# Will this change to a Trainium2 kernel pass its check?

The kernel runs 4 model parts in a row (falcon, t5enc, olmo, t5dec) on the 8 cores of one Trainium2 chip. It is written with Tile and Bass and kept as a source tree under src/, which a build step joins into one file. The check builds it, runs it in the instruction-level simulator with the race detector on, and compares the outputs with a reference. The source before the change passes.

## The change

~~~diff
--- a/src/common/columns.py
+++ b/src/common/columns.py
@@ -1,5 +1,6 @@
 from src.common import norms
 from src.common.dims import ACT, ALU, BF, CORES, D, F32, GROUP, KT, P
+from src.common.exchange import LANES
 from src.common.proj import COLUMN, accumulate
 FLIGHT = 6.5
 def gather(k, spot, own, squares=None, skip=0):
@@ -10,7 +11,7 @@
         every = k.put("squares", [CORES, n], F32, skip=n * 4)
         outs.append(every[:])
     k.lanes[0] += 1
-    with k.tc.collective(replica_groups=GROUP, shared_outs=outs, sems=len(outs), stream=(k.channel, "columns", k.lanes[0] % 2)) as cc:
+    with k.tc.collective(replica_groups=GROUP, shared_outs=outs, sems=len(outs), stream=(k.channel, "columns", k.lanes[0] % LANES)) as cc:
         inc = cc.remote_dma_broadcast_einops(full[:], own.rearrange("p m t -> p (m t)"), remote_sem=cc.sems[0], repeat="R p f -> S p R f")
         if squares is not None:
             cc.remote_dma_broadcast_einops(every[:], squares, remote_sem=cc.sems[1], repeat="R p f -> S (R p) f")
@@ -22,7 +23,7 @@
     _, count, n = own.shape
     full = k.put(spot, [P, CORES, count * n], BF, skip)
     k.lanes[0] += 1
-    with k.tc.collective(replica_groups=GROUP, shared_outs=[full[:]], sems=1, stream=(k.channel, "columns", k.lanes[0] % 2)) as cc:
+    with k.tc.collective(replica_groups=GROUP, shared_outs=[full[:]], sems=1, stream=(k.channel, "columns", k.lanes[0] % LANES)) as cc:
         inc = cc.remote_dma_broadcast_einops(full[:], own.rearrange("p m t -> p (m t)"), remote_sem=cc.sems[0], repeat="R p f -> S p R f")
         cc.wait_inc(cc.sems[0], inc, acquire=[full[:]])
     return full[:].rearrange("p r (j t) -> p r j t", j=count)
--- a/src/common/exchange.py
+++ b/src/common/exchange.py
@@ -10,7 +10,7 @@
     ht = k.put(spot, [P, CORES, count * BLOCK], BF)
     gather(k, ht, hown, [(lo * BLOCK, min(lo + step, count) * BLOCK) for lo in range(0, count, step)])
     return ht
-LANES = 3
+LANES = 4
 def scatter_rows(k, dst, src):
     k.lanes[0] += 1
     with k.tc.collective(replica_groups=GROUP, shared_outs=[dst], sems=1, stream=(k.channel, k.lanes[0] % LANES)) as cc:
--- a/src/common/flip.py
+++ b/src/common/flip.py
@@ -3,7 +3,7 @@
     rows, size = part.rows, part.size
     hown = k.put("hown", [P, part.count, KT, SHARE], BF, skip=part.first * KT * SHARE * 2)
     source = xn[rows, :].rearrange("r (k p) -> r k p" if natural else "r (p k) -> r k p", k=KT)
-    banks = k.ring(k.banks[2:4])
+    banks = k.ring(k.banks[-2:])
     spread = lambda v, half: v[:, half * 8 : half * 8 + 8].unsqueeze(1).unsqueeze(3).to_broadcast([P, part.count, 8, SHARE])
     for half in range(2):
         flat = banks.next([P, 8, size], BF)
--- a/src/common/partial.py
+++ b/src/common/partial.py
@@ -39,8 +39,10 @@
             if len(self.arriving) > 1:
                 yield from self.adds(banks)
     def finish(self, banks):
+        wait = FLIGHT
         while self.arriving:
-            yield idle(FLIGHT, True)
+            yield idle(wait, True)
+            wait = 3.0
             for _, us, _ in self.adds(banks):
                 yield busy(us, True)
 
--- a/src/common/parts.py
+++ b/src/common/parts.py
@@ -20,6 +20,7 @@
         return [(s, min(2, self.last - s)) for s in range(self.first, self.last, 2)]
 ALL = Part(0, 8)
 FALCON_MAIN, FALCON_TAIL = Part(0, 6), Part(6, 8)
+NEXT_MAIN = FALCON_MAIN
 ENC_MAIN, ENC_TAIL = Part(4, 6), Part(0, 4)
 OLMO, DEC = Part(4, 6), Part(4, 5)
 
--- a/src/common/plan.py
+++ b/src/common/plan.py
@@ -28,8 +28,8 @@
     "yrow": _at((ROWS + 16 * KB, 4, "start o_out")),
     "kc": _all(CROSS, 4 * KB),
     "vc": _all(CROSS + 4 * KB, 4 * KB),
-    "ht": _at((HT, 32, "start f_attn"), (HT, 24, "f_out e_qkv"), (HT, 8, "e_out o_qkv")),
-    "ht2": _at((HT + 24 * KB, 8, "f_out e_in"), (HT + 8 * KB, 16, "e_out o_qkv")),
+    "ht": _at((HT, 24, "start e_attn"), (HT, 8, "e_out o_qkv")),
+    "ht2": _at((HT + 24 * KB, 8, "start e_in"), (HT + 8 * KB, 16, "e_out o_qkv")),
     "xt": _at((HT + 24 * KB, 8, "o_in o_mlp"), (HT + 24 * KB, 8, "d_in d_mlp")),
     "mixf": _at((HT, 8, "o_attn o_out"), (HT, 4, "d_self d_cross")),
     "yf": _at((HT + 8 * KB, 8, "o_out o_mlp"), (HT + 4 * KB, 4, "d_self d_mlp")),
@@ -47,7 +47,7 @@
     "qt": _heads(QKV, QKV + 9 * KB),
     "kt": _heads(QKV + 4 * KB, QKV + 10 * KB),
     "v": _heads(QKV + 8 * KB, QKV + 11 * KB),
-    "vt": _at((QKV + 12 * KB, 4, "f_qkv f_qkv"), (QKV + 12 * KB, 4, "e_qkv e_qkv")),
+    "vt": _at((QKV + 12 * KB, 4, "f_qkv f_out"), (QKV + 12 * KB, 4, "e_qkv e_qkv")),
     "hid": _at((QKV, 12, "f_mlp f_mlp"), (QKV, 4, "e_mlp e_mlp"), (QKV, 4, "o_mlp o_mlp"), (QKV, 4, "d_mlp d_mlp")),
     "hid2": _at((QKV + 12 * KB, 4, "f_mlp e_in"), (QKV + 4 * KB, 5, "e_mlp o_out")),
     "memt": _at((WORK, 16, "start f_qkv")),
@@ -83,6 +83,6 @@
     def __init__(self, scores, probs, mix, proj):
         self.scores, self.probs, self.mix, self.proj = scores, probs, mix, proj
 WIDE = AttentionBanks((0, 2), (4, 5), 6, (7,))
-def narrow(half):
-    return AttentionBanks(half[:1], half[2:3], half[3], half)
+TAIL_HIGH = AttentionBanks((4, 6), (2,), 3, HIGH)
+TAIL_LOW = AttentionBanks((0, 2), (4,), 5, LOW)
 
--- a/src/common/show.py
+++ b/src/common/show.py
@@ -4,7 +4,7 @@
 def steps(k, x, out, blocks, after=None):
     if after:
         yield until(lambda: after.done)
-    flips = k.ring(k.banks[2:4])
+    flips = k.ring(k.banks[-2:])
     for b in blocks:
         rows = k.put("orow", [P, D], BF)
         for half in range(2):
--- a/src/falcon/layer.py
+++ b/src/falcon/layer.py
@@ -1,13 +1,15 @@
-from src.common import norms, publish, residual, rows
+from src.common import flip, norms, publish, residual, rows
 from src.common.attention import Attention
-from src.common.chains import Side, fork, idle, join
+from src.common.chains import Side, busy, fork, idle, join
 from src.common.dims import BF, D, F32, P
+from src.common.exchange import BLOCK, gather_blocks
 from src.common.heads_out import HeadsOut
 from src.common.parts import ALL, FALCON_MAIN, FALCON_TAIL
-from src.common.plan import HIGH, LOW, WIDE, narrow
-from src.common.renew import normed
-from src.falcon import alibi, mlp, qkv
+from src.common.plan import HIGH, LOW, TAIL_HIGH, WIDE
+from src.common.renew import GATHER, NORM, normed
+from src.falcon import alibi, mlp
 from src.falcon import config as c
+from src.falcon.qkv import Qkv
 def inputs(k):
     x = rows.load_own(k, k.ins["falcon_x"])
     vecs = k.vectors.load("falcon", "g_a b_a b_q b_k b_v")
@@ -20,26 +22,27 @@
     k = k.at("f_in", HIGH, "main")
     yield fork(memory)
     yield idle(8.0)
-    ht = yield from normed(k, x, ALL, norms.layer_norm, c.EPS, vecs["g_a"], vecs["b_a"])
+    ht, ht2 = yield from all_normed(k, x, vecs)
     k.consts.more()
     k = k.at("f_qkv", LOW)
     gap = alibi.band(k)
     soon()
-    q, keys, v = yield from qkv.steps(k, ht, vecs)
+    qkv = Qkv(k, vecs)
+    yield from qkv.steps(k, ht, FALCON_MAIN)
     yield join(memory)
     k = k.at("f_attn", LOW)
     mixt, x1 = k.put("mixt", [P, 2, c.TOKENS], BF), k.put("x", [P, D], F32)
     bias = lambda i: lambda n, count: (k.consts.pick[32 * n : 32 * n + 2, i, 0:count], bias_rows[32 * n : 32 * n + 2, :])
     def attention(here, part, banks):
         out = HeadsOut(here, part, mixt, here.stream.use("falcon.w_o"), residual.add_to(here, x, x1), here.ring(banks.proj), bias(0))
-        return out, Attention(here, banks, c.HEAD, q, keys, v, lambda qb: qb + 1, lambda h, qb: alibi.of_block(gap, h, qb), 1.0, out.done)
+        return out, Attention(here, banks, c.HEAD, qkv.q, qkv.keys, qkv.v, lambda qb: qb + 1, lambda h, qb: alibi.of_block(gap, h, qb), 1.0, out.done)
     out, heads = attention(k, FALCON_MAIN, WIDE)
     yield from out.beside(heads.steps(FALCON_MAIN.blocks))
     y = k.shared["y0"] = k.put("yrow", [P, D], BF)
     adds = Side(tail_adds(k, Side(tail_mlp(k, x1, vecs, bias))))
-    before = Side(tail_attention(k, attention, adds))
+    before = Side(tail_attention(k, qkv, ht2, attention, adds))
     yield fork(before)
-    k = k.at("f_out", LOW)
+    k = k.at("f_out", LOW[:2])
     yield from out.rest(k.ring())
     ht = yield from normed(k, x1, FALCON_MAIN, norms.layer_norm, c.EPS, vecs["g_m"], vecs["b_m"])
     yield join(before)
@@ -48,9 +51,21 @@
     partial, banks = yield from mlp.steps(k, ht, FALCON_MAIN, "hid", vecs, residual.add_to(k, x1, y), bias(1), adds)
     yield from partial.finish(banks)
     return y, k.shared["tail mlp"]
-def tail_attention(k, attention, adds):
+def all_normed(k, x, vecs):
+    xn = k.put("xn", [P, D], BF)
+    norms.layer_norm(k, x, xn, ALL.rows, c.EPS)
+    yield idle(NORM, True)
+    hown = flip.rows_to_channels(k, xn, ALL, vecs["g_a"], vecs["b_a"])
+    yield busy(1.5)
+    split = FALCON_MAIN.count * BLOCK
+    ht = gather_blocks(k, "ht", hown[:, 0:split], FALCON_MAIN.count)
+    ht2 = gather_blocks(k, "ht2", hown[:, split:], FALCON_TAIL.count)
+    yield idle(GATHER)
+    return ht, ht2
+def tail_attention(k, qkv, ht, attention, adds):
     k = k.at("f_out", HIGH, "tail")
-    out, heads = attention(k, FALCON_TAIL, narrow(HIGH))
+    yield from qkv.steps(k, ht, FALCON_TAIL)
+    out, heads = attention(k, FALCON_TAIL, TAIL_HIGH)
     yield from heads.steps(FALCON_TAIL.blocks)
     yield from out.flush()
     k.shared["tail"] = out
--- a/src/falcon/qkv.py
+++ b/src/falcon/qkv.py
@@ -1,20 +1,21 @@
 from src.common import flip, proj
 from src.common.dims import ALU, BF, HEADS_DIM, P
-from src.common.parts import ALL
 from src.falcon import config as c
-def steps(k, ht, vecs):
-    q, keys, vt = (k.put(spot, [P, 2, c.TOKENS], BF) for spot in ("qt", "kt", "vt"))
-    v = k.put("v", [P, c.BLOCKS, HEADS_DIM], BF)
-    banks, flips = k.ring(k.banks[0:3]), k.ring(k.banks[3:4])
-    def biased(out, bias, scale, tokens):
-        def done(m, psum):
-            k.dve.tensor_scalar(out=out[:, m, tokens], in0=psum[:], scalar1=bias[:, m : m + 1], scalar2=scale, op0=ALU.add, op1=ALU.mult)
-        return done
-    for chunk in ALL.chunks(4):
-        tokens = ALL.tokens(chunk)
-        for name, out, scale in (("v", vt, 1.0), ("q", q, c.SCALE), ("k", keys, 1.0)):
-            w = k.stream.use("falcon.w_" + name)
-            yield from proj.transposed(k, w, range(2), ht, chunk, biased(out, vecs["b_" + name], scale, tokens), banks)
-        flip.columns_to_rows(k, vt, v, tokens, flips)
-    return q, keys, v
+class Qkv:
+    def __init__(self, k, vecs):
+        self.vecs = vecs
+        self.q, self.keys, self.vt = (k.put(spot, [P, 2, c.TOKENS], BF) for spot in ("qt", "kt", "vt"))
+        self.v = k.put("v", [P, c.BLOCKS, HEADS_DIM], BF)
+    def steps(self, k, ht, part):
+        banks, flips = k.ring(k.banks[:-1]), k.ring(k.banks[-1:])
+        def biased(out, bias, scale, tokens):
+            def done(m, psum):
+                k.dve.tensor_scalar(out=out[:, m, tokens], in0=psum[:], scalar1=bias[:, m : m + 1], scalar2=scale, op0=ALU.add, op1=ALU.mult)
+            return done
+        for chunk in part.chunks(4):
+            tokens = part.tokens(chunk)
+            for name, out, scale in (("v", self.vt, 1.0), ("q", self.q, c.SCALE), ("k", self.keys, 1.0)):
+                w = k.stream.use("falcon.w_" + name)
+                yield from proj.transposed(k, w, range(2), ht, chunk, biased(out, self.vecs["b_" + name], scale, tokens), banks)
+            flip.columns_to_rows(k, self.vt, self.v, tokens, flips)
 
--- a/src/olmo/layer.py
+++ b/src/olmo/layer.py
@@ -3,12 +3,13 @@
 from src.common.chains import Side, busy, fork, idle, join
 from src.common.dims import ACT, ALU, BF, F32, KT, P
 from src.common.parts import OLMO
-from src.common.plan import HIGH, LOW, narrow
+from src.common.plan import HIGH, LOW, AttentionBanks
 from src.common.renew import as_is
 from src.common.wide_glu import WideGlu
 from src.olmo import qkv
 from src.olmo import config as c
 from src.olmo.config import Columns
+MAIN_HIGH = AttentionBanks((4, 5), (6,), 7, ())
 def main(k, x, before, vecs, late):
     k = k.at("o_in", HIGH, "main")
     xt = yield from as_is(k, x, OLMO)
@@ -20,7 +21,7 @@
     mixt = k.put("mixt", [P, 2, c.TOKENS], BF)
     def done(qb, flat):
         k.copy(mixt[:, :, qb * P : (qb + 1) * P], flat[:])
-    heads = Attention(k, narrow(HIGH), c.HEAD, q, keys, v, lambda qb: qb + 1, lambda h, qb: k.consts.causal[:, (1 - qb) * P :], c.SCALE, done)
+    heads = Attention(k, MAIN_HIGH, c.HEAD, q, keys, v, lambda qb: qb + 1, lambda h, qb: k.consts.causal[:, (1 - qb) * P :], c.SCALE, done)
     yield from heads.steps(OLMO.blocks)
     mixed = columns.gather(k, "mixf", mixt[:])
     yield fork(Side(publish.steps(k, x, OLMO, k.outs[1], "y1_main"), True))
--- a/src/t5enc/layer.py
+++ b/src/t5enc/layer.py
@@ -4,11 +4,13 @@
 from src.common.dims import ACT, BF, D, F32, P
 from src.common.heads_out import HeadsOut
 from src.common.parts import ENC_MAIN, ENC_TAIL, FALCON_MAIN
-from src.common.plan import HIGH, LOW, narrow
+from src.common.plan import HIGH, LOW, TAIL_LOW, AttentionBanks
 from src.common.renew import normed
-from src.t5enc import bias, qkv
+from src.t5enc import bias
 from src.t5enc import config as c
+from src.t5enc.qkv import Qkv
 TILES = c.OWN_HIDDEN // P
+MAIN_HIGH = AttentionBanks((4, 0), (6, 2), 7, HIGH)
 def main(k, x, before, flat, vecs, late):
     k = k.at("e_in", HIGH, "main")
     ht = yield from normed(k, x, FALCON_MAIN, norms.rms_norm, c.EPS, vecs["g_a"])
@@ -16,22 +18,24 @@
     k = k.at("e_qkv", HIGH)
     yield fork(Side(publish.steps(k, x, FALCON_MAIN, k.outs[0], "y0_main"), True))
     band = bias.band(k, flat)
-    q, keys, v = yield from qkv.steps(k, ht)
+    qkv = Qkv(k)
+    yield from qkv.keys_and_values(k, ht)
     k = k.at("e_attn", HIGH)
     mixt, x1 = k.put("mixt", [P, 2, c.TOKENS], BF), k.put("x", [P, D], F32)
     def attention(here, part, banks):
         out = HeadsOut(here, part, mixt, here.stream.use("t5enc.w_o"), residual.add_to(here, x, x1), here.ring(banks.proj))
-        return out, Attention(here, banks, c.HEAD, q, keys, v, lambda qb: c.BLOCKS, lambda h, qb: bias.of_block(band, h, qb), 1.0, out.done)
-    out, heads = attention(k, ENC_MAIN, narrow(HIGH))
+        return out, Attention(here, banks, c.HEAD, qkv.q, qkv.keys, qkv.v, lambda qb: c.BLOCKS, lambda h, qb: bias.of_block(band, h, qb), 1.0, out.done)
+    out, heads = attention(k, ENC_MAIN, MAIN_HIGH)
     yield from heads.steps(ENC_MAIN.blocks)
     y = k.shared["y1"] = k.put("yrow", [P, D], BF)
     down = Side(tail_down(k))
     after = Side(tail_mlp(k, x1, vecs, down))
     adds = Side(tail_adds(k, after))
-    before = Side(tail_attention(k, attention, adds))
+    before = Side(tail_attention(k, qkv, ht, attention, adds))
     yield fork(before)
-    k = k.at("e_out", HIGH)
+    k = k.at("e_out", HIGH[2:])
     yield from out.rest(k.ring())
+    yield until(lambda: "tail queries" in k.shared)
     ht = yield from normed(k, x1, ENC_MAIN, norms.rms_norm, c.EPS, vecs["g_m"])
     yield join(before)
     k = k.at("e_mlp", HIGH)
@@ -44,9 +48,11 @@
     return y, (after, down)
 def mlp(k, ht, part, spot, x1, y):
     return glu.Glu(k, ACT.Gelu_apprx_tanh, TILES, ht, part, spot, residual.add_to(k, x1, y), glu.weights(k, "t5enc"))
-def tail_attention(k, attention, adds):
+def tail_attention(k, qkv, ht, attention, adds):
     k = k.at("e_out", LOW, "tail")
-    out, heads = attention(k, ENC_TAIL, narrow(LOW))
+    yield from qkv.project(k, "q", ht, (0, 4), k.ring())
+    k.shared["tail queries"] = True
+    out, heads = attention(k, ENC_TAIL, TAIL_LOW)
     yield from heads.steps(ENC_TAIL.blocks)
     yield from out.flush()
     k.shared["tail"] = out
--- a/src/t5enc/qkv.py
+++ b/src/t5enc/qkv.py
@@ -2,21 +2,22 @@
 from src.common.dims import ALU, BF, HEADS_DIM, P
 from src.common.parts import FALCON_MAIN
 from src.t5enc import config as c
-def steps(k, ht):
-    q, keys, vt = (k.put(spot, [P, 2, c.TOKENS], BF) for spot in ("qt", "kt", "vt"))
-    v = k.put("v", [P, c.BLOCKS, HEADS_DIM], BF)
-    banks, flips = k.ring(k.banks[0:3]), k.ring(k.banks[3:4])
-    def scaled(out, scale, tokens):
+class Qkv:
+    def __init__(self, k):
+        self.q, self.keys, self.vt = (k.put(spot, [P, 2, c.TOKENS], BF) for spot in ("qt", "kt", "vt"))
+        self.v = k.put("v", [P, c.BLOCKS, HEADS_DIM], BF)
+    def project(self, k, name, ht, chunk, banks):
+        out, scale, tokens = {"q": (self.q, c.SCALE), "k": (self.keys, 1.0), "v": (self.vt, 1.0)}[name] + (FALCON_MAIN.tokens(chunk),)
         def done(m, psum):
             if scale == 1.0:
                 k.copy(out[:, m, tokens], psum[:])
             else:
                 k.dve.tensor_scalar(out=out[:, m, tokens], in0=psum[:], scalar1=scale, scalar2=None, op0=ALU.mult)
-        return done
-    for chunk in FALCON_MAIN.chunks(4):
-        tokens = FALCON_MAIN.tokens(chunk)
-        for name, out, scale in (("v", vt, 1.0), ("q", q, c.SCALE), ("k", keys, 1.0)):
-            yield from proj.transposed(k, k.stream.use("t5enc.w_" + name), range(2), ht, chunk, scaled(out, scale, tokens), banks)
-        flip.columns_to_rows(k, vt, v, tokens, flips)
-    return q, keys, v
+        yield from proj.transposed(k, k.stream.use("t5enc.w_" + name), range(2), ht, chunk, done, banks)
+    def keys_and_values(self, k, ht):
+        banks, flips = k.ring(k.banks[:-1]), k.ring(k.banks[-1:])
+        for chunk in FALCON_MAIN.chunks(4):
+            for name in "vk" if chunk[0] == 0 else "vqk":
+                yield from self.project(k, name, ht, chunk, banks)
+            flip.columns_to_rows(k, self.vt, self.v, FALCON_MAIN.tokens(chunk), flips)
 
~~~

## Review

The diff changes the phase spans of "ht", "ht2" and "vt" and the size of "ht" in src/common/plan.py, and replaces the bank sets of narrow. This look starts from those hunks: which offsets and phase spans does the plan give each spot, and which other spots lie on the same bytes while falcon's tail still needs "ht2", "vt" and "qt"?

~~~text
$ cat -n src/common/plan.py | sed -n '1,80p'
1	KB = 1024
2	STAGES = (
3	    "start f_in f_qkv f_attn f_out f_mlp e_in e_qkv e_attn e_out e_mlp "
4	    "o_in o_qkv o_attn o_out o_mlp d_in d_self d_cross d_mlp"
5	).split()
6	CONST, ROWS, CROSS, HT, QKV, WORK, Y, STREAM, TOP = (n * KB for n in (0, 6, 26, 34, 66, 82, 123, 147, 207))
7	def _all(offset, size):
8	    return [(offset, size, "start", "d_mlp")]
9	def _at(*places):
10	    return [(offset, int(size * KB), *when.split()) for offset, size, when in places]
11	def _attn(offset, size):
12	    return _at(*((offset, size, when) for when in ("f_attn f_out", "e_attn e_out", "o_attn o_attn", "d_self d_cross")))
13	def _heads(offset, small):
14	    return _at((offset, 4, "f_qkv f_out"), (offset, 4, "e_qkv e_out"), (small, 1, "o_qkv o_attn"), (small, 1, "d_self d_cross"))
15	SPOTS = {
16	    "ident": _all(CONST, 256),
17	    "sel": _all(CONST + 256, 2048),
18	    "pick": _all(CONST + 2304, 128),
19	    "ones": _all(CONST + 2432, 256),
20	    "causal": _all(CONST + 2688, 512),
21	    "eps": _all(CONST + 3200, 32),
22	    "vecs": _all(CONST + 3232, 992),
23	    "onesf": _all(CONST + 4224, 512),
24	    "stat": _all(CONST + 4736, 1408),
25	    "x": _at((ROWS, 8, "start o_out")),
26	    "xn": _at((ROWS + 8 * KB, 4, "start o_out")),
27	    "hown": _at((ROWS + 12 * KB, 4, "start o_out")),
28	    "yrow": _at((ROWS + 16 * KB, 4, "start o_out")),
29	    "kc": _all(CROSS, 4 * KB),
30	    "vc": _all(CROSS + 4 * KB, 4 * KB),
31	    "ht": _at((HT, 32, "start f_attn"), (HT, 24, "f_out e_qkv"), (HT, 8, "e_out o_qkv")),
32	    "ht2": _at((HT + 24 * KB, 8, "f_out e_in"), (HT + 8 * KB, 16, "e_out o_qkv")),
33	    "xt": _at((HT + 24 * KB, 8, "o_in o_mlp"), (HT + 24 * KB, 8, "d_in d_mlp")),
34	    "mixf": _at((HT, 8, "o_attn o_out"), (HT, 4, "d_self d_cross")),
35	    "yf": _at((HT + 8 * KB, 8, "o_out o_mlp"), (HT + 4 * KB, 4, "d_self d_mlp")),
36	    "x1t": _at((HT + 16 * KB, 8, "o_out d_in")),
37	    "hidf": _at((Y, 24, "o_mlp o_mlp"), (Y, 12, "d_mlp d_mlp")),
38	    "hidf2": _at((HT, 8, "o_mlp o_mlp")),
39	    "squared": _at((QKV + 9 * KB, 4, "o_out o_out"), (ROWS, 4, "o_mlp d_mlp")),
40	    "squares": _at((QKV + 13 * KB, 2, "o_out o_out"), (ROWS + 4 * KB, 2, "o_mlp d_mlp")),
41	    "scale": _at((QKV + 15 * KB, 1, "o_out o_out"), (ROWS + 6 * KB, 1, "o_mlp d_mlp")),
42	    "own": _at((QKV, 1, "o_out o_out"), (ROWS + 8 * KB, 1, "o_mlp d_mlp")),
43	    "own2": _at((ROWS + 9 * KB, 2, "d_in d_mlp")),
44	    "temp": _at((WORK + 24 * KB, 8, "o_out o_out"), (ROWS + 12 * KB, 4, "o_mlp d_in")),
45	    "orow": _at((ROWS + 16 * KB, 4, "d_in d_mlp")),
46	    "h": _at((HT + 8 * KB, 4, "d_in d_mlp")),
47	    "qt": _heads(QKV, QKV + 9 * KB),
48	    "kt": _heads(QKV + 4 * KB, QKV + 10 * KB),
49	    "v": _heads(QKV + 8 * KB, QKV + 11 * KB),
50	    "vt": _at((QKV + 12 * KB, 4, "f_qkv f_qkv"), (QKV + 12 * KB, 4, "e_qkv e_qkv")),
51	    "hid": _at((QKV, 12, "f_mlp f_mlp"), (QKV, 4, "e_mlp e_mlp"), (QKV, 4, "o_mlp o_mlp"), (QKV, 4, "d_mlp d_mlp")),
52	    "hid2": _at((QKV + 12 * KB, 4, "f_mlp e_in"), (QKV + 4 * KB, 5, "e_mlp o_out")),
53	    "memt": _at((WORK, 16, "start f_qkv")),
54	    "memt2": _at((Y, 16, "start f_qkv")),
55	    "mrow": _at((QKV, 16, "start f_in")),
56	    "s": _attn(WORK, 8),
57	    "p": _attn(WORK + 8 * KB, 4),
58	    "pt": _attn(WORK + 12 * KB, 4),
59	    "mix": _attn(WORK + 16 * KB, 1),
60	    "mixt": _at(*((WORK + 20 * KB, 4, when) for when in ("f_attn f_out", "e_attn e_out", "o_attn o_attn", "d_self d_cross"))),
61	    "band": _at((WORK + 24 * KB, 16, "start f_out"), (WORK + 24 * KB, 12, "e_qkv e_out")),
62	    "rope": _at((WORK + 24 * KB, 8, "o_in o_qkv")),
63	    "turned": _at((WORK + 32 * KB, 4, "o_qkv o_qkv")),
64	    "spin": _at((QKV + 12 * KB, 4, "o_qkv o_qkv")),
65	    "junk": _at((QKV, 1, "o_qkv o_qkv")),
66	    "brow": _at((WORK + 40 * KB, 1, "start e_in")),
67	    "gate": _at(*((WORK + 36 * KB, 4, when) for when in ("e_mlp o_out", "o_mlp d_mlp"))),
68	    "ysend": _at((Y + 16 * KB, 8, "start o_out")),
69	    "yrecv": _at((Y, 16, "f_attn o_out")),
70	    "stream": _all(STREAM, TOP - STREAM),
71	    "early": _at((WORK, 24, "f_mlp e_qkv"), (WORK, 24, "e_mlp o_qkv"), (WORK, 24, "o_out d_in")),
72	    "late": _at((WORK + 24 * KB, 8, "f_mlp e_in")),
73	}
74	def check():
75	    at = {s: i for i, s in enumerate(STAGES)}
76	    live = [(name, o, o + n, at[a], at[b]) for name, spots in SPOTS.items() for o, n, a, b in spots]
77	    for i, (name, lo, hi, a, b) in enumerate(live):
78	        assert lo % 32 == 0 and hi <= TOP and a <= b, name
79	        for other, lo2, hi2, a2, b2 in live[:i]:
80	            assert hi <= lo2 or hi2 <= lo or b < a2 or b2 < a, f"{name} and {other} share bytes"
~~~

The plan answers the byte question: "ht2" at HT+24 KB runs to e_in, "qt" and "kt" to f_out or e_out, and "vt" now runs to f_out by the diff. The diff also replaces narrow and stream.use orders. From the names in those hunks: where are banks, scores, probs, streams and lanes set or consumed over src/?

~~~text
$ grep -rnE 'banks\.(scores|probs|mix|proj)|\.banks|lanes|narrow|NEXT_MAIN|LANES|def (at|put|ring|use|next|pair|transposed|gather_blocks|gather)\b|w_q|tail queries' src
src/common/flip.py:6:    banks = k.ring(k.banks[2:4])
src/common/proj.py:20:def transposed(k, w, columns, ht, chunk, done, banks):
src/common/heads_out.py:6:        self.k, self.part, self.mixt, self.banks = k, part, mixt, banks
src/common/heads_out.py:13:            self.running.append(self.rows.groups(self.pairs.pop(0), self.banks))
src/common/heads_out.py:22:                        self.running.append(self.rows.adds(self.banks))
src/common/heads_out.py:29:                yield from self.rows.adds(self.banks)
src/common/heads_out.py:31:        self.banks.places = banks.places
src/common/arena.py:9:    def put(self, stage, spot, shape, dtype, skip=0):
src/common/arena.py:26:    def next(self, shape, dtype):
src/common/stream.py:66:    def use(self, key):
src/common/plan.py:86:def narrow(half):
src/common/columns.py:5:def gather(k, spot, own, squares=None, skip=0):
src/common/columns.py:12:    k.lanes[0] += 1
src/common/columns.py:13:    with k.tc.collective(replica_groups=GROUP, shared_outs=outs, sems=len(outs), stream=(k.channel, "columns", k.lanes[0] % 2)) as cc:
src/common/columns.py:24:    k.lanes[0] += 1
src/common/columns.py:25:    with k.tc.collective(replica_groups=GROUP, shared_outs=[full[:]], sems=1, stream=(k.channel, "columns", k.lanes[0] % 2)) as cc:
src/common/attention.py:8:        self.scores, self.flips, self.mix_bank = k.ring(banks.scores), k.ring(banks.probs), banks.mix
src/common/show.py:7:    flips = k.ring(k.banks[2:4])
src/common/show.py:19:    flat, mine = k.arena.bank(k.banks[2], [P, 2, P], BF), k.put("own", [P, HEADS_DIM], BF, skip=512)
src/common/exchange.py:3:def gather(k, dst, src, pieces):
src/common/exchange.py:9:def gather_blocks(k, spot, hown, count, step=2):
src/common/exchange.py:13:LANES = 3
src/common/exchange.py:15:    k.lanes[0] += 1
src/common/exchange.py:16:    with k.tc.collective(replica_groups=GROUP, shared_outs=[dst], sems=1, stream=(k.channel, k.lanes[0] % LANES)) as cc:
src/common/glu.py:10:        self.hid, self.banks = k.put(spot, [P, tiles, part.count * P], BF), k.ring()
src/common/glu.py:16:                gate, up, opened = self.banks.next([P, n], F32), self.banks.next([P, n], F32), gates.next([P, n], F32)
src/common/glu.py:26:        yield from self.rows.run(self.banks)
src/common/kernel.py:8:        self.arena, self.turns, self.lanes = Arena(sbuf, psum), [0], [0]
src/common/kernel.py:10:        self.stage, self.banks, self.channel = "start", None, None
src/common/kernel.py:13:    def at(self, stage, banks=None, channel=None):
src/common/kernel.py:15:        here.stage, here.banks, here.channel = stage, banks or self.banks, channel or self.channel
src/common/kernel.py:17:    def put(self, spot, shape, dtype, skip=0):
src/common/kernel.py:21:    def ring(self, banks=None):
src/common/kernel.py:22:        return Ring(self.arena.bank, banks or self.banks)
src/t5dec/config.py:11:SHARDS = spec("t5dec", columns="w_q w_k w_v w_o w_cq w_ck w_cv w_co w_gate w_up w_down", vector="g_c g_m")
src/t5dec/config.py:17:    for name in ("w_q", "w_k", "w_v"):
src/t5dec/layer.py:22:    q = yield from heads_of(k, "w_q", h, "qt", c.SCALE)
src/olmo/config.py:10:SHARDS = spec("olmo", columns="w_q w_k w_v w_o w_gate w_up w_down", vector="g_qn g_kn g_a2 g_m2")
src/olmo/config.py:13:    for name in ("w_q", "w_k", "w_v"):
src/olmo/layer.py:6:from src.common.plan import HIGH, LOW, narrow
(60 lines in all)
~~~

The grep showed that src/common/stream.py:66 sets use, src/common/proj.py:20 sets transposed, and lanes is one shared list at src/common/kernel.py:8. The diff moves w_v, w_q and w_k uses into tail sides. From that name: in which order does the stream place weights, when does it release them, and what does use demand?

~~~text
$ cat -n src/common/stream.py | sed -n '1,80p'
1	from src.common import plan
2	from src.common.arena import size_of
3	from src.common.dims import BF, P
4	from src.common.loads import SHORT, burst
5	UNIT = 8 * plan.KB
6	SEMS = 12
7	class Weight:
8	    def __init__(self, cut, per_unit, tiles):
9	        self.cut, self.per_unit, self.tiles = cut, per_unit, tiles
10	    def part(self, kt, lo, hi):
11	        if self.cut == "tiles":
12	            return self.tiles[kt // self.per_unit][:, kt % self.per_unit, lo:hi]
13	        unit = lo // self.per_unit
14	        return self.tiles[unit][:, kt, lo - unit * self.per_unit : hi - unit * self.per_unit]
15	class Stream:
16	    def __init__(self, k, queue):
17	        self.k, self.queue = k, queue
18	        self.room = plan.SPOTS["stream"][0][1]
19	        self.head, self.weights, self.turn = 0, {}, 0
20	        self.sems = [k.tc.alloc_semaphore(f"stream{i}") for i in range(SEMS)]
21	    def send(self, k, loads):
22	        skips = {}
23	        for key, source, cut, spot in loads:
24	            if spot == "rewind":
25	                self.head, spot = 0, "stream"
26	            if len(source.shape) == 4:
27	                self.weights[key] = self._unit(k, source, spot, skips)
28	                continue
29	            _, k_tiles, n = source.shape
30	            count, size = (k_tiles, n) if cut == "tiles" else (n, k_tiles)
31	            per_unit = min(count, UNIT // (size * size_of(BF)))
32	            tiles = []
33	            for lo in range(0, count, per_unit):
34	                hi = min(lo + per_unit, count)
35	                view = source[:, lo:hi, :] if cut == "tiles" else source[:, :, lo:hi]
36	                place = spot(lo // per_unit) if callable(spot) else spot
37	                tiles.append(self._unit(k, view, place, skips))
38	            self.weights[key] = Weight(cut, per_unit, tiles)
39	    def _unit(self, k, source, spot, skips):
40	        shape = list(source.shape)
41	        size = size_of(BF)
42	        for n in shape[1:]:
43	            size *= n
44	        if spot == "stream":
45	            if self.head + size > self.room:
46	                self.head = 0
47	            skip, self.head = self.head, self.head + size
48	        else:
49	            skip = skips.get(spot, 0)
50	            skips[spot] = skip + size
51	        tile = k.put(spot, shape, BF, skip)
52	        if len(shape) == 4:
53	            moves = [(tile[:, :, j, :], source[:, :, j, :]) for j in range(shape[2])]
54	        elif source.ap[1][0] == shape[2] or shape[2] * size_of(BF) <= SHORT:
55	            moves = [(tile[:], source)]
56	        else:
57	            moves = [(tile[:, j, :], source[:, j, :]) for j in range(shape[1])]
58	        self.load(tile, moves)
59	        return tile
60	    def load(self, tile, moves):
61	        sem = self.sems[self.turn % SEMS]
62	        self.turn += 1
63	        burst(self.k, self.queue, sem, [tile], moves)
64	    def has(self, key):
65	        return key in self.weights
66	    def use(self, key):
67	        return self.weights[key]
68	def by_channel(w):
69	    return w[:, :].rearrange("(p k) n -> p k n", p=P)
70	def by_row(w):
71	    return w[:, :].rearrange("(k p) n -> p k n", p=P)
~~~

From the same diff hunks that call stream.use with falcon.w_v and t5enc.w_q: beside the stream class, which lists over src/ name these weights, and which orders of chunks or repeated uses do those lists give?

~~~text
$ grep -rnE 'def (loads|order|uses|pieces|slices|weights|steps|plan|tiles|spec)|LOADS|"w_v|w_o"|Stream\(|TAIL\b|FALCON_TAIL|ENC_TAIL|w_qkv|for name in' src
src/common/parts.py:22:FALCON_MAIN, FALCON_TAIL = Part(0, 6), Part(6, 8)
src/common/parts.py:23:ENC_MAIN, ENC_TAIL = Part(4, 6), Part(0, 4)
src/common/publish.py:4:def steps(k, y, part, out, name, when=None):
src/common/vectors.py:6:        return {name: self._one(f"{layer}_{name}", natural) for name in names.split()}
src/common/attention.py:11:    def steps(self, blocks):
src/common/show.py:4:def steps(k, x, out, blocks, after=None):
src/common/glu.py:27:def weights(k, layer):
src/common/glu.py:28:    return [k.stream.use(f"{layer}.{name}") for name in ("w_gate", "w_up", "w_down")]
src/common/shards.py:5:def spec(prefix, **kinds):
src/common/shards.py:7:    return {f"{prefix}_{name}": splits[kind] for kind, names in kinds.items() for name in names.split()}
src/common/kernel.py:12:        self.stream = Stream(self.at("start"), self.sp)
src/t5dec/config.py:13:    for name in ("w_ck", "w_cv"):
src/t5dec/config.py:15:def loads(ins):
src/t5dec/config.py:17:    for name in ("w_q", "w_k", "w_v"):
src/t5dec/config.py:19:    for name in ("w_o", "w_cq", "w_co", "w_gate", "w_up"):
src/t5dec/layer.py:28:    h = yield from attend(k, "w_o", ONE_BLOCK, q, keys, v, 1, lambda h, qb: k.consts.causal[:, P:], x_own, x1, vecs["g_c"])
src/t5dec/memory.py:13:def steps(k, rows):
src/build.py:189:    for name in ["src.main", *LOADED]:
src/build.py:193:    for name in order:
src/olmo/config.py:11:def loads(ins):
src/olmo/config.py:13:    for name in ("w_q", "w_k", "w_v"):
src/olmo/config.py:15:    yield "w_o", by_row(w("w_o")), "tiles", "stream"
src/olmo/config.py:17:        for name in ("w_gate", "w_up"):
src/olmo/layer.py:32:        yield busy(columns.project(k, k.stream.use("olmo.w_o"), mixed, out[:], m))
src/olmo/qkv.py:14:def steps(k, xt, gain, turns):
src/olmo/qkv.py:18:    for i, name in enumerate(("w_q", "w_k", "w_v")):
src/falcon/config.py:10:def loads(ins):
src/falcon/config.py:12:    for name in ("w_q", "w_k", "w_v"):
src/falcon/config.py:14:    yield "w_o", by_row(w("w_o")), "tiles", "stream"
src/falcon/layer.py:6:from src.common.parts import ALL, FALCON_MAIN, FALCON_TAIL
src/falcon/layer.py:34:        out = HeadsOut(here, part, mixt, here.stream.use("falcon.w_o"), residual.add_to(here, x, x1), here.ring(banks.proj), bias(0))
src/falcon/layer.py:53:    out, heads = attention(k, FALCON_TAIL, narrow(HIGH))
src/falcon/layer.py:54:    yield from heads.steps(FALCON_TAIL.blocks)
src/falcon/layer.py:65:    ht = yield from normed(k, x1, FALCON_TAIL, norms.layer_norm, c.EPS, vecs["g_m"], vecs["b_m"], "ht2")
src/falcon/layer.py:67:    partial, banks = yield from mlp.steps(k, ht, FALCON_TAIL, "hid2", vecs, residual.add_to(k, x1, k.shared["y0"]), bias(1))
src/falcon/layer.py:71:    yield from publish.steps(k, k.shared["y0"], FALCON_TAIL, k.outs[0], "y0_tail")
src/falcon/mlp.py:7:def steps(k, ht, part, spot, vecs, take, bias, first=None):
src/falcon/qkv.py:5:def steps(k, ht, vecs):
src/t5enc/config.py:11:def loads(ins):
src/t5enc/config.py:13:    for name in ("w_q", "w_k", "w_v"):
(49 lines in all)
~~~

The listing of src/common/stream.py showed that lines 44-51 put each weight at the spot its loads name, and that use at line 67 only looks the weight up. src/t5enc/config.py:13 names w_q. The plan gives "early" WORK to WORK+24 KB until e_qkv, while "s" lies at WORK in e_attn. In which spot does w_q lie?

~~~text
$ cat -n src/t5enc/config.py | sed -n '1,34p'
1	from src.common.dims import CORES, HEADS_DIM
2	from src.common.shards import spec
3	from src.common.stream import by_channel, by_row
4	TOKENS, BLOCKS, HEAD, HIDDEN = 768, 6, 64, 5120
5	HEADS = HEADS_DIM // HEAD
6	OWN_HIDDEN = HIDDEN // CORES
7	EPS = 1e-6
8	SCALE = 0.125
9	DISTANCES = 2 * TOKENS - 1
10	SHARDS = spec("t5enc", columns="w_q w_k w_v w_gate w_up", rows="w_o w_down pos_bias")
11	def loads(ins):
12	    w = lambda name: ins["t5enc_" + name]
13	    for name in ("w_q", "w_k", "w_v"):
14	        yield name, by_channel(w(name)), "tiles", "early"
15	    yield "w_o", by_row(w("w_o")), "tiles", "stream"
16	    yield "w_gate", by_channel(w("w_gate")), "tiles", "rewind"
17	    yield "w_up", by_channel(w("w_up")), "tiles", "stream"
18	    yield "w_down", by_row(w("w_down")), "tiles", "stream"
~~~

t5enc w_q lies in "early" (src/t5enc/config.py:13-14), first in the skips, and "s" lies at WORK in e_attn, yet the new tail reads w_q in e_out. Following put and Arena from src/common/arena.py:9: what becomes of an old tile when another is put over its bytes, and how is a later read of it handled?

~~~text
$ cat -n src/common/arena.py | sed -n '1,45p'
1	from src.common import plan
2	class Arena:
3	    def __init__(self, sbuf, psum):
4	        plan.check()
5	        self.sbuf, self.psum, self.count = sbuf, psum, 0
6	    def _name(self, spot):
7	        self.count += 1
8	        return f"{spot}_{self.count}"
9	    def put(self, stage, spot, shape, dtype, skip=0):
10	        at = plan.STAGES.index(stage)
11	        for offset, size, a, b in plan.SPOTS[spot]:
12	            if plan.STAGES.index(a) <= at <= plan.STAGES.index(b):
13	                break
14	        else:
15	            raise ValueError(f"{spot} is not live in {stage}")
16	        columns = size_of(dtype)
17	        for n in shape[1:]:
18	            columns *= n
19	        assert skip + columns <= size, f"{spot}: {shape} at {skip} takes more than {size} bytes"
20	        return self.sbuf.tile(list(shape), dtype, name=self._name(spot), offset=offset + skip)
21	    def bank(self, bank, shape, dtype):
22	        return self.psum.tile(list(shape), dtype, name=self._name("bank"), offset=bank * 2 * plan.KB)
23	class Ring:
24	    def __init__(self, take, places):
25	        self.take, self.places, self.turn = take, places, 0
26	    def next(self, shape, dtype):
27	        place = self.places[self.turn % len(self.places)]
28	        self.turn += 1
29	        return self.take(place, shape, dtype)
30	def size_of(dtype):
31	    return {"float32": 4, "bfloat16": 2, "int32": 4}[str(dtype).split(".")[-1]]
~~~

The same hunk of src/t5enc/layer.py runs MAIN_HIGH attention before the tail is forked. From src/common/attention.py:8, which the bank grep printed: at which lines does attention put "s" and the probability tiles, and of what size and with what skip, so that the bytes of w_q can be compared?

~~~text
$ cat -n src/common/attention.py | sed -n '1,60p'
1	from src.common.chains import busy
2	from src.common.dims import ALU, BANK, BF, F32, HEADS_DIM, P
3	from src.common.softmax import Softmax
4	class Attention:
5	    def __init__(self, k, banks, e, q, keys, v, key_blocks, band, scale, done):
6	        self.k, self.e, self.q, self.keys, self.v, self.key_blocks, self.band, self.scale, self.done = k, e, q, keys, v, key_blocks, band, scale, done
7	        self.soft, self.heads = Softmax(k), HEADS_DIM // e
8	        self.scores, self.flips, self.mix_bank = k.ring(banks.scores), k.ring(banks.probs), banks.mix
9	        self.pts, self.mixes, self.inverses = k.slots("pt", 2048, 2), k.slots("mix", 512, 2), k.slots("stat", 32, 4, 640)
10	        self.shifts, self.probs, self.ready, self.total, self.out, self.mixed = {}, {}, {}, {}, {}, []
11	    def steps(self, blocks):
12	        work = [(qb, h) for qb in blocks for h in range(self.heads)]
13	        for i in range(len(work) + 3):
14	            if i < len(work):
15	                self._score(*work[i])
16	            if 0 < i <= len(work):
17	                self._weigh(*work[i - 1])
18	            while self.mixed:
19	                self._hand_on(self.mixed.pop())
20	            if 1 < i <= len(work) + 1:
21	                self._flip(*work[i - 2])
22	            if i > 2:
23	                self._mix(*work[i - 3])
24	            yield busy(0.2 + 0.19 * self.key_blocks(work[min(i, len(work) - 1)][0]))
25	        self._hand_on(self.mixed.pop())
26	    def _score(self, qb, h):
27	        k, e, n = self.k, self.e, self.key_blocks(qb)
28	        m, row, keys = h * e // P, h * e % P, n * P
29	        s = self.scores.next([P, keys], F32)
30	        for lo in range(0, keys, BANK):
31	            hi = min(lo + BANK, keys)
32	            k.pe.matmul(s[:, lo:hi], lhsT=self.q[row : row + e, m, qb * P : (qb + 1) * P], rhs=self.keys[row : row + e, m, lo:hi], start=True, stop=True)
33	        if h == 0:
34	            self.total[qb] = self.soft.sums(self.heads)
35	        self.shifts[qb, h] = self.soft.shifted(s, keys, self.band(h, qb), self.scale) if self.band else self.soft.plain(s, keys)
36	    def _weigh(self, qb, h):
37	        self.probs[qb, h] = self.soft.exponentials(*self.shifts.pop((qb, h)), self.total[qb][:, h : h + 1])
38	    def _flip(self, qb, h):
39	        k, p, n = self.k, self.probs.pop((qb, h)), self.key_blocks(qb)
40	        flat, pt = self.flips.next([P, n, P], BF), self.pts.next([P, n, P], BF)
41	        for j in range(n):
42	            k.pe.transpose(out=flat[:, j, :], in_=p[:, j * P : (j + 1) * P], identity=k.consts.ident[:])
43	        k.copy(pt[:], flat[:])
44	        self.ready[qb, h] = pt
45	    def _mix(self, qb, h):
46	        k, e, pt, n = self.k, self.e, self.ready.pop((qb, h)), self.key_blocks(qb)
47	        if h == 0:
48	            self.out[qb] = k.arena.bank(self.mix_bank, [P, HEADS_DIM], F32)
49	        out = self.out[qb]
50	        for j in range(n):
51	            k.pe.matmul(out[:, h * e : (h + 1) * e], lhsT=pt[:, j, :], rhs=self.v[:, j, h * e : (h + 1) * e], start=j == 0, stop=j == n - 1)
52	        if h == self.heads - 1:
53	            inverse, mix = self.inverses.next([P, self.heads], F32), self.mixes.next([P, HEADS_DIM], BF)
54	            k.dve.reciprocal(inverse[:], self.total[qb][:])
55	            weigh = inverse[:].unsqueeze(2).to_broadcast([P, self.heads, e])
56	            k.dve.tensor_tensor(out=mix[:].rearrange("p (h e) -> p h e", e=e), in0=out[:].rearrange("p (h e) -> p h e", e=e), in1=weigh, op=ALU.mult)
57	            self.mixed.append((qb, mix))
58	    def _hand_on(self, mixed):
59	        k, (qb, mix) = self.k, mixed
60	        flat = self.flips.next([P, 2, P], BF)
~~~

src/common/arena.py:20 places a tile at a fixed offset without looking at older tiles, and src/common/attention.py puts no "s" itself; lines 7 and 35 send that to Softmax. From that class name: which bytes from WORK does it write for s and p, and does t5enc plain or shifted take them?

~~~text
$ cat -n src/common/softmax.py | sed -n '1,40p'
1	from src.common.dims import ACT, ALU, BF, F32, P
2	from src.common.norms import FREE
3	HUGE = 3.0e38
4	class Softmax:
5	    def __init__(self, k):
6	        self.k = k
7	        self.scores, self.probs = k.slots("s", 4096, 2), k.slots("p", 2048, 2)
8	        self.low, self.total = k.slots("stat", 32, 8, 256), k.slots("stat", 32, 4, 512)
9	    def sums(self, heads):
10	        return self.total.next([P, heads], F32)
11	    def shifted(self, scores, keys, band, scale):
12	        s, low = self.scores.next([P, keys], F32), self.low.next([P, 1], F32)
13	        self.k.dve.tensor_tensor_reduce(out=s[:], in0=scores[:, 0:keys], in1=band, scale=-scale, scalar=HUGE, op0=ALU.add, op1=ALU.min, accum_out=low[:])
14	        return s[:], low, -1.0
15	    def plain(self, scores, keys):
16	        low = self.low.next([P, 1], F32)
17	        self.k.dve.reduce_max(out=low[:], in_=scores[:, 0:keys], axis=FREE, negate=True)
18	        return scores[:, 0:keys], low, 1.0
19	    def exponentials(self, s, low, sign, total):
20	        p = self.probs.next([P, s.shape[-1]], BF)
21	        self.k.act.activation(out=p[:], in_=s, func=ACT.Exp, bias=low[:], scale=sign, accum_out=total)
22	        return p
~~~

The arena rests on sbuf.tile with an explicit offset at src/common/arena.py:20. From that call: which files of the library say what happens when a tile is placed over a live one, and what is done with a read of a tile that was already released or overwritten?

~~~text
$ grep -rnE 'already released|after release|released tile|use.after|stale|overwritten|overlap' lib/concourse
(library or docs, not printed)
~~~

src/common/softmax.py:7 and 12 place two s slots of 4096 bytes from WORK and 13 writes them. Still open is what sbuf.tile with an offset does with an older tile that has a later reader. Which pages in docs state how such tiles are released and ordered?

~~~text
$ grep -rnE 'offset=|releas|deadlock|same bytes|last (use|read|access)' docs
(library or docs, not printed)
~~~

The same open question from src/common/kernel.py:17 and the pool object behind sbuf.tile: how does the kernel create its pools, and which lines over src/ end or release a tile, so that the lifetime of the w_q tile is known?

~~~text
$ grep -rnE 'tile_pool|release|sbuf =|psum =|manual|bufs=|Arena\(|TileContext|late\b.*send|stream\.send' src
src/schedule.py:19:    with tc.sbuf_pool(name="arena", bufs=1) as sbuf, tc.psum_pool(name="banks", bufs=1) as psum, tc.manual_schedule(engines=ORDERED):
src/schedule.py:24:    send = lambda here, prefix, loads: k.stream.send(here, [(f"{prefix}.{key}", *rest) for key, *rest in loads])
src/common/kernel.py:8:        self.arena, self.turns, self.lanes = Arena(sbuf, psum), [0], [0]
src/t5dec/layer.py:52:        psum = banks.next([P, N], F32)
~~~

src/schedule.py:19 opens one arena pool under tc.manual_schedule. The docs grep pointed to docs/trainium-docs/programming-models/02-tile.md lines 48 to 65 and 246: explicit offsets may overlap, a first write waits for earlier tiles there, and a release depends on all accessors. What exactly is stated for a reader that comes after the overlapping write?

~~~text
$ cat -n docs/trainium-docs/programming-models/02-tile.md | sed -n '46,68p'
(library or docs, not printed)
~~~

The page lines 48 and 62 say that a first write waits for the last use of earlier tiles on its bytes, and that one single instruction which both reads a tile and writes another on its bytes ends the compile in a deadlock; a later reader in another instruction is not that case. The lanes, bank sets, "ht" index offsets and tail chunk order were not opened further. What does the check report for w_q and s?

## Verdict

1. The change moves the t5enc w_q projection for chunk (0, 4) from e_qkv, before attention, to tail_attention in e_out. That side is forked after heads.steps(ENC_MAIN.blocks) has been emitted.
2. src/t5enc/config.py:13-14 loads w_q first into "early", which plan.py:71 places at WORK until e_qkv. Stream.use (stream.py:67) merely returns the old tile, so the stage check of put does not see this late read.
3. softmax.py:7 and 12-13 write s slots of 4096 bytes at WORK (plan.py:56) through shifted, called at attention.py:35 with the t5enc band. Before, the w_q readers preceded these writes.
4. Per 02-tile.md:48, the first write of s waits for the last use of w_q. That use is now the tail projection. It is emitted after main attention's matmuls, and src/schedule.py:19 fixes orders manually; PE is likely among the ordered engines. Main attention's exp, transposes and mix matmuls need s, so the projection waits for matmuls that wait for s, and s waits for the projection: a cycle.
5. plan.check passes on these lines: "vt" to f_out ends before hid2 at f_mlp, and "ht" and "ht2" are disjoint. Reuse of "ht" at HT is guarded by the "tail queries" until.
6. Open, less weighty: four lanes and their semaphores, bank sharing between main and tail, the chunk index in proj.transposed, and slicing of hown.
The cycle weighs most: deadlock at build.

Forecast: deadlock.

## The check

~~~text
tile_stack_falcon_t5_olmo_t5dec_b.py: 45 modules, 1589 lines
E   concourse.bass_interp.DeadlockException: Deadlock detected!
E   Tile stream_424_2184 (needed by I-8131, InstRemoteWaitInc from src/common/loads.py:3) is waiting for a slot of tag 'offset=199680 bytes=8192 bufs=1 align_bytes=32' of pool 'arena' (bufs=1); all of that tag's slots are held by stream_416_2142.
E   Tile stream_780_4686 (needed by I-8181, InstRemoteWaitInc from src/common/loads.py:3) is waiting for a slot of tag 'offset=191488 bytes=8192 bufs=1 align_bytes=32' of pool 'arena' (bufs=1); all of that tag's slots are held by stream_423_2178.
E   Tile stream_775_4661 (needed by I-8156, InstRemoteWaitInc from src/common/loads.py:3) is waiting for a slot of tag 'offset=150528 bytes=8192 bufs=1 align_bytes=32' of pool 'arena' (bufs=1); live tiles on the bytes of that tag's free slots: stream_417_2148, stream_418_2153.
E   Tile stream_776_4666 (needed by I-8161, InstRemoteWaitInc from src/common/loads.py:3) is waiting for a slot of tag 'offset=158720 bytes=8192 bufs=1 align_bytes=32' of pool 'arena' (bufs=1); live tiles on the bytes of that tag's free slots: stream_418_2153, stream_419_2158.
E   Tile stream_777_4671 (needed by I-8166, InstRemoteWaitInc from src/common/loads.py:3) is waiting for a slot of tag 'offset=166912 bytes=8192 bufs=1 align_bytes=32' of pool 'arena' (bufs=1); live tiles on the bytes of that tag's free slots: stream_419_2158, stream_420_2163.
E   Tile stream_778_4676 (needed by I-8171, InstRemoteWaitInc from src/common/loads.py:3) is waiting for a slot of tag 'offset=175104 bytes=8192 bufs=1 align_bytes=32' of pool 'arena' (bufs=1); live tiles on the bytes of that tag's free slots: stream_420_2163, stream_421_2168.
E   Tile stream_779_4681 (needed by I-8176, InstRemoteWaitInc from src/common/loads.py:3) is waiting for a slot of tag 'offset=183296 bytes=8192 bufs=1 align_bytes=32' of pool 'arena' (bufs=1); live tiles on the bytes of that tag's free slots: stream_421_2168, stream_422_2173.
E   Tile s_550_3772 (needed by I-3774, InstCustomDveAnt from src/common/softmax.py:13) is waiting for a slot of tag 'offset=83968 bytes=3072 bufs=1 align_bytes=32' of pool 'arena' (bufs=1); live tiles on the bytes of that tag's free slots: early_413_2127.
E   Tile bank_556_3783 (needed by I-3784, InstMatmult from src/common/attention.py:32) is waiting for a slot of tag 'offset=8192 bytes=4096 bufs=1 align_bytes=32' of pool 'banks' (bufs=1); all of that tag's slots are held by bank_548_3768.
E   If the tiles on a line above must be live at the same time, raise bufs= for their tag or give some of them another tag.
E   If tiles on the same bytes must be live at the same time, give one of them other bytes, for example with offset= or a larger ring window.
Core 0 deadlocked waiting for tile slot stream_424_2184 (space=SB, bytes=1048576, tag=Some("offset=199680 bytes=8192 bufs=1 align_bytes=32_arena_95")) in I-8131
Core 0 deadlocked waiting for tile slot stream_780_4686 (space=SB, bytes=1048576, tag=Some("offset=191488 bytes=8192 bufs=1 align_bytes=32_arena_95")) in I-8181
Core 0 deadlocked waiting for tile slot stream_775_4661 (space=SB, bytes=1048576, tag=Some("offset=150528 bytes=8192 bufs=1 align_bytes=32_arena_95")) in I-8156
Core 0 deadlocked waiting for tile slot stream_776_4666 (space=SB, bytes=1048576, tag=Some("offset=158720 bytes=8192 bufs=1 align_bytes=32_arena_95")) in I-8161
Core 0 deadlocked waiting for tile slot stream_777_4671 (space=SB, bytes=1048576, tag=Some("offset=166912 bytes=8192 bufs=1 align_bytes=32_arena_95")) in I-8166
Core 0 deadlocked waiting for tile slot stream_778_4676 (space=SB, bytes=1048576, tag=Some("offset=175104 bytes=8192 bufs=1 align_bytes=32_arena_95")) in I-8171
Core 0 deadlocked waiting for tile slot stream_779_4681 (space=SB, bytes=1048576, tag=Some("offset=183296 bytes=8192 bufs=1 align_bytes=32_arena_95")) in I-8176
Core 0 deadlocked waiting for tile slot s_550_3772 (space=SB, bytes=393216, tag=Some("offset=83968 bytes=3072 bufs=1 align_bytes=32_arena_95")) in I-3774
Core 0 deadlocked waiting for tile slot bank_556_3783 (space=PSUM, bytes=524288, tag=Some("offset=8192 bytes=4096 bufs=1 align_bytes=32_banks_98")) in I-3784
(cores stuck: [0]; every core's waits and its program are in check.log)
1 failed
~~~

## Finding the cause

The check reported a deadlock at the build: s_550 at byte 83968, which is WORK, finds early_413 live on its bytes. The stream tiles also wait, and stream_416 holds 199680. From src/schedule.py:24: at which points are the weights of each layer sent, relative to the sides that free other bytes?

~~~text
$ cat -n src/schedule.py | sed -n '1,60p'
1	from concourse import mybir
2	from src.common.chains import Driver, Side
3	from src.common.consts import Consts
4	from src.common.dims import BF, HEADS_DIM, P
5	from src.common.kernel import Kernel
6	from src.common.vectors import Vectors
7	from src.falcon import config as falcon_config
8	from src.falcon import layer as falcon
9	from src.olmo import config as olmo_config
10	from src.olmo import layer as olmo
11	from src.t5dec import config as t5dec_config
12	from src.t5dec import layer as t5dec
13	from src.t5dec import memory
14	from src.t5enc import bias
15	from src.t5enc import config as t5enc_config
16	from src.t5enc import layer as t5enc
17	ORDERED = {mybir.EngineType.PE, mybir.EngineType.Activation, mybir.EngineType.DVE, mybir.EngineType.Pool}
18	def run(tc, ins, outs):
19	    with tc.sbuf_pool(name="arena", bufs=1) as sbuf, tc.psum_pool(name="banks", bufs=1) as psum, tc.manual_schedule(engines=ORDERED):
20	        driver = Driver()
21	        driver.run(program(Kernel(tc, ins, outs, sbuf, psum)))
22	def program(k):
23	    ins = k.ins
24	    send = lambda here, prefix, loads: k.stream.send(here, [(f"{prefix}.{key}", *rest) for key, *rest in loads])
25	    k.consts, k.vectors = Consts(k), Vectors(k)
26	    k.sends, k.receives = k.slots("ysend", 4096, 2), k.at("f_attn").slots("yrecv", 8192, 2)
27	    k.shared.update(kc=k.put("kc", [P, 2, t5dec_config.MEMORY], BF), vc=k.put("vc", [P, memory.BLOCKS, HEADS_DIM], BF))
28	    own = falcon.inputs(k.at("f_in"))
29	    slots = k.slots("mrow", 4096, 4)
30	    first = memory.rows_in(k, range(4), slots)
31	    send(k, "t5dec", t5dec_config.memory_loads(ins))
32	    others = memory.rows_in(k, range(4, memory.BLOCKS), slots)
33	    send(k, "falcon", falcon_config.loads(ins))
34	    load = k.vectors.load
35	    enc_vecs, olmo_vecs, dec_vecs = load("t5enc", "g_a g_m"), load("olmo", "g_a2 g_m2"), load("t5dec", "g_a g_c g_m", True)
36	    flat = bias.skewed(k)
37	    def soon():
38	        k.vectors.start(k.pool)
39	        bias.skew(k, flat)
40	    def in_falcon(here):
41	        send(here, "falcon", falcon_config.late_loads(ins))
42	        send(here, "t5enc", t5enc_config.loads(ins))
43	    def in_t5enc(here):
44	        send(here, "olmo", olmo_config.loads(ins))
45	    y, tail = yield from falcon.main(k, *own, Side(memory.steps(k, first + others)), soon, in_falcon)
46	    y, tail = yield from t5enc.main(k, y, tail, flat, enc_vecs, in_t5enc)
47	    y, last = yield from olmo.main(k, y, tail, olmo_vecs, lambda here: send(here, "t5dec", t5dec_config.loads(ins)))
48	    yield from t5dec.main(k, y, last, dec_vecs)
~~~

The same question for the list side: which loads over src/ name "early", "late", "rewind" or "stream" as the spot of a weight, so that a home for the t5enc w_q free of s can be chosen?

~~~text
$ grep -rnE '"(early|late|rewind|stream)"|TOKENS, |HIDDEN =' src
src/common/stream.py:18:        self.room = plan.SPOTS["stream"][0][1]
src/common/stream.py:24:            if spot == "rewind":
src/common/stream.py:25:                self.head, spot = 0, "stream"
src/common/stream.py:44:        if spot == "stream":
src/common/plan.py:70:    "stream": _all(STREAM, TOP - STREAM),
src/common/plan.py:71:    "early": _at((WORK, 24, "f_mlp e_qkv"), (WORK, 24, "e_mlp o_qkv"), (WORK, 24, "o_out d_in")),
src/common/plan.py:72:    "late": _at((WORK + 24 * KB, 8, "f_mlp e_in")),
src/t5dec/config.py:5:TOKENS, HEAD, HIDDEN, MEMORY = 128, 64, 5120, 1024
src/t5dec/config.py:7:OWN_HIDDEN = HIDDEN // CORES
src/t5dec/config.py:14:        yield name, by_channel(ins["t5dec_" + name]), "tiles", "stream"
src/t5dec/config.py:18:        yield name, by_row(w(name)), "tiles", "early"
src/t5dec/config.py:20:        yield name, by_row(w(name)), "tiles", "stream"
src/olmo/config.py:4:TOKENS, BLOCKS, HEAD, HIDDEN = 256, 2, 128, 8192
src/olmo/config.py:6:OWN_HIDDEN = HIDDEN // CORES
src/olmo/config.py:14:        yield name, by_row(w(name)), "tiles", "early"
src/olmo/config.py:15:    yield "w_o", by_row(w("w_o")), "tiles", "stream"
src/olmo/config.py:18:            yield f"{name}{lo // 256}", by_row(w(name))[:, :, lo : lo + 256], "tiles", "stream"
src/olmo/config.py:23:        yield f"w_down{i}", view[:, :, lo : min(lo + 2, tiles), :], "tiles", "stream"
src/falcon/config.py:4:TOKENS, BLOCKS, HEAD, HIDDEN = 1024, 8, 64, 8192
src/falcon/config.py:6:OWN_HIDDEN = HIDDEN // CORES
src/falcon/config.py:13:        yield name, by_channel(w(name)), "tiles", "stream"
src/falcon/config.py:14:    yield "w_o", by_row(w("w_o")), "tiles", "stream"
src/falcon/config.py:15:    yield "w_up", by_channel(w("w_up")), "tiles", "stream"
src/falcon/config.py:17:    yield "w_down", by_row(ins["falcon_w_down"]), "tiles", lambda unit: "late" if unit == 3 else "stream"
src/t5enc/config.py:4:TOKENS, BLOCKS, HEAD, HIDDEN = 768, 6, 64, 5120
src/t5enc/config.py:6:OWN_HIDDEN = HIDDEN // CORES
src/t5enc/config.py:14:        yield name, by_channel(w(name)), "tiles", "early"
src/t5enc/config.py:15:    yield "w_o", by_row(w("w_o")), "tiles", "stream"
src/t5enc/config.py:16:    yield "w_gate", by_channel(w("w_gate")), "tiles", "rewind"
src/t5enc/config.py:17:    yield "w_up", by_channel(w("w_up")), "tiles", "stream"
src/t5enc/config.py:18:    yield "w_down", by_row(w("w_down")), "tiles", "stream"
~~~

For the same choice, the changed t5enc main has to be followed: in which order do main, tail_attention, tail_mlp and the waits between them emit their work, and where does each stage put ht, ht2 and hid2?

~~~text
$ cat -n src/t5enc/layer.py | sed -n '12,85p'
12	TILES = c.OWN_HIDDEN // P
13	MAIN_HIGH = AttentionBanks((4, 0), (6, 2), 7, HIGH)
14	def main(k, x, before, flat, vecs, late):
15	    k = k.at("e_in", HIGH, "main")
16	    ht = yield from normed(k, x, FALCON_MAIN, norms.rms_norm, c.EPS, vecs["g_a"])
17	    yield join(before)
18	    k = k.at("e_qkv", HIGH)
19	    yield fork(Side(publish.steps(k, x, FALCON_MAIN, k.outs[0], "y0_main"), True))
20	    band = bias.band(k, flat)
21	    qkv = Qkv(k)
22	    yield from qkv.keys_and_values(k, ht)
23	    k = k.at("e_attn", HIGH)
24	    mixt, x1 = k.put("mixt", [P, 2, c.TOKENS], BF), k.put("x", [P, D], F32)
25	    def attention(here, part, banks):
26	        out = HeadsOut(here, part, mixt, here.stream.use("t5enc.w_o"), residual.add_to(here, x, x1), here.ring(banks.proj))
27	        return out, Attention(here, banks, c.HEAD, qkv.q, qkv.keys, qkv.v, lambda qb: c.BLOCKS, lambda h, qb: bias.of_block(band, h, qb), 1.0, out.done)
28	    out, heads = attention(k, ENC_MAIN, MAIN_HIGH)
29	    yield from heads.steps(ENC_MAIN.blocks)
30	    y = k.shared["y1"] = k.put("yrow", [P, D], BF)
31	    down = Side(tail_down(k))
32	    after = Side(tail_mlp(k, x1, vecs, down))
33	    adds = Side(tail_adds(k, after))
34	    before = Side(tail_attention(k, qkv, ht, attention, adds))
35	    yield fork(before)
36	    k = k.at("e_out", HIGH[2:])
37	    yield from out.rest(k.ring())
38	    yield until(lambda: "tail queries" in k.shared)
39	    ht = yield from normed(k, x1, ENC_MAIN, norms.rms_norm, c.EPS, vecs["g_m"])
40	    yield join(before)
41	    k = k.at("e_mlp", HIGH)
42	    late(k)
43	    main_mlp = mlp(k, ht, ENC_MAIN, "hid", x1, y)
44	    yield from main_mlp.up()
45	    yield join(adds)
46	    yield from main_mlp.down()
47	    yield from main_mlp.rows.finish(main_mlp.banks)
48	    return y, (after, down)
49	def mlp(k, ht, part, spot, x1, y):
50	    return glu.Glu(k, ACT.Gelu_apprx_tanh, TILES, ht, part, spot, residual.add_to(k, x1, y), glu.weights(k, "t5enc"))
51	def tail_attention(k, qkv, ht, attention, adds):
52	    k = k.at("e_out", LOW, "tail")
53	    yield from qkv.project(k, "q", ht, (0, 4), k.ring())
54	    k.shared["tail queries"] = True
55	    out, heads = attention(k, ENC_TAIL, TAIL_LOW)
56	    yield from heads.steps(ENC_TAIL.blocks)
57	    yield from out.flush()
58	    k.shared["tail"] = out
59	    yield fork(adds)
60	def tail_adds(k, after):
61	    k = k.at("e_out", LOW, "tail")
62	    yield from k.shared["tail"].rest(k.ring())
63	    yield fork(after)
64	def tail_mlp(k, x1, vecs, down):
65	    k = k.at("e_out", LOW, "tail")
66	    ht = yield from normed(k, x1, ENC_TAIL, norms.rms_norm, c.EPS, vecs["g_m"], None, "ht2")
67	    k = k.at("e_mlp", LOW)
68	    yield until(lambda: k.stream.has("t5enc.w_down"))
69	    both = k.shared["tail mlp"] = mlp(k, ht, ENC_TAIL, "hid2", x1, k.shared["y1"])
70	    yield from both.up()
71	    yield fork(down)
72	def tail_down(k):
73	    mlp = k.shared["tail mlp"]
74	    yield from mlp.down()
75	    yield from mlp.rows.finish(mlp.banks)
76	    yield fork(Side(publish.steps(k.at("e_mlp", LOW, "publish"), k.shared["y1"], ENC_TAIL, k.outs[1], "y1_tail", lambda: "decoder" in k.shared), True))
~~~

The falcon tail still reads ht2 at HT+24 KB in f_mlp, and those bytes are named by no spot of the plan between e_qkv and e_mlp. In which order does the falcon layer emit its tail, and what does falcon leave pending when t5enc begins?

~~~text
$ cat -n src/falcon/layer.py | sed -n '36,92p'
36	    def attention(here, part, banks):
37	        out = HeadsOut(here, part, mixt, here.stream.use("falcon.w_o"), residual.add_to(here, x, x1), here.ring(banks.proj), bias(0))
38	        return out, Attention(here, banks, c.HEAD, qkv.q, qkv.keys, qkv.v, lambda qb: qb + 1, lambda h, qb: alibi.of_block(gap, h, qb), 1.0, out.done)
39	    out, heads = attention(k, FALCON_MAIN, WIDE)
40	    yield from out.beside(heads.steps(FALCON_MAIN.blocks))
41	    y = k.shared["y0"] = k.put("yrow", [P, D], BF)
42	    adds = Side(tail_adds(k, Side(tail_mlp(k, x1, vecs, bias))))
43	    before = Side(tail_attention(k, qkv, ht2, attention, adds))
44	    yield fork(before)
45	    k = k.at("f_out", LOW[:2])
46	    yield from out.rest(k.ring())
47	    ht = yield from normed(k, x1, FALCON_MAIN, norms.layer_norm, c.EPS, vecs["g_m"], vecs["b_m"])
48	    yield join(before)
49	    k = k.at("f_mlp", LOW)
50	    late(k)
51	    partial, banks = yield from mlp.steps(k, ht, FALCON_MAIN, "hid", vecs, residual.add_to(k, x1, y), bias(1), adds)
52	    yield from partial.finish(banks)
53	    return y, k.shared["tail mlp"]
54	def all_normed(k, x, vecs):
55	    xn = k.put("xn", [P, D], BF)
56	    norms.layer_norm(k, x, xn, ALL.rows, c.EPS)
57	    yield idle(NORM, True)
58	    hown = flip.rows_to_channels(k, xn, ALL, vecs["g_a"], vecs["b_a"])
59	    yield busy(1.5)
60	    split = FALCON_MAIN.count * BLOCK
61	    ht = gather_blocks(k, "ht", hown[:, 0:split], FALCON_MAIN.count)
62	    ht2 = gather_blocks(k, "ht2", hown[:, split:], FALCON_TAIL.count)
63	    yield idle(GATHER)
64	    return ht, ht2
65	def tail_attention(k, qkv, ht, attention, adds):
66	    k = k.at("f_out", HIGH, "tail")
67	    yield from qkv.steps(k, ht, FALCON_TAIL)
68	    out, heads = attention(k, FALCON_TAIL, TAIL_HIGH)
69	    yield from heads.steps(FALCON_TAIL.blocks)
70	    yield from out.flush()
71	    k.shared["tail"] = out
72	    yield fork(adds)
73	def tail_adds(k, after):
74	    k = k.at("f_out", HIGH, "tail")
75	    k.shared["tail mlp"] = after
76	    yield from k.shared["tail"].rest(k.ring())
77	    yield fork(after)
78	def tail_mlp(k, x1, vecs, bias):
79	    k = k.at("f_out", HIGH, "tail")
80	    ht = yield from normed(k, x1, FALCON_TAIL, norms.layer_norm, c.EPS, vecs["g_m"], vecs["b_m"], "ht2")
81	    k = k.at("f_mlp", LOW)
82	    partial, banks = yield from mlp.steps(k, ht, FALCON_TAIL, "hid2", vecs, residual.add_to(k, x1, k.shared["y0"]), bias(1))
83	    yield fork(Side(tail_end(k, partial, banks), True))
84	def tail_end(k, partial, banks):
85	    yield from partial.finish(banks)
86	    yield from publish.steps(k, k.shared["y0"], FALCON_TAIL, k.outs[0], "y0_tail")
~~~

src/schedule.py:40-42 sends the t5enc weights at f_mlp, before the falcon tail may emit its next ht2, so HT+24 KB is no home for w_q. The stream is: gate 20 KB, up 20 KB, down 20 KB, with w_o under the second unit of w_down. Does w_q at 40 KB of the stream, under the first unit of w_down, cure the cycle?

The message names s_550 of softmax.py:13 at byte 83968 (82 KB, which is WORK), waiting while early_413 is live there. early_413 is likely t5enc.w_q, the first weight that src/t5enc/config.py:13-14 puts in "early" at skip 0. The change moved its last reader to src/t5enc/layer.py:53, project "q" in tail_attention, forked at line 35 after the heads.steps of line 29. Main attention must write s at WORK first, and the PE order (src/schedule.py:17-19) puts that projection behind main attention's matmuls. So s waits for the release of w_q, and the projection waits behind matmuls that need s. The waiting score bank_556 and the stream tiles likely follow from the same cycle; stream_416 at 199680 (48 KB into the stream) is likely w_o.

~~~diff
--- a/src/common/stream.py
+++ b/src/common/stream.py
@@ -23,6 +23,8 @@
         for key, source, cut, spot in loads:
             if spot == "rewind":
                 self.head, spot = 0, "stream"
+            elif isinstance(spot, int):
+                self.head, spot = spot, "stream"
             if len(source.shape) == 4:
                 self.weights[key] = self._unit(k, source, spot, skips)
                 continue
--- a/src/t5enc/config.py
+++ b/src/t5enc/config.py
@@ -1,6 +1,6 @@
 from src.common.dims import CORES, HEADS_DIM
 from src.common.shards import spec
-from src.common.stream import by_channel, by_row
+from src.common.stream import UNIT, by_channel, by_row
 TOKENS, BLOCKS, HEAD, HIDDEN = 768, 6, 64, 5120
 HEADS = HEADS_DIM // HEAD
 OWN_HIDDEN = HIDDEN // CORES
@@ -10,8 +10,9 @@
 SHARDS = spec("t5enc", columns="w_q w_k w_v w_gate w_up", rows="w_o w_down pos_bias")
 def loads(ins):
     w = lambda name: ins["t5enc_" + name]
-    for name in ("w_q", "w_k", "w_v"):
+    for name in ("w_k", "w_v"):
         yield name, by_channel(w(name)), "tiles", "early"
+    yield "w_q", by_channel(w("w_q")), "tiles", 5 * UNIT
     yield "w_o", by_row(w("w_o")), "tiles", "stream"
     yield "w_gate", by_channel(w("w_gate")), "tiles", "rewind"
     yield "w_up", by_channel(w("w_up")), "tiles", "stream"
~~~

The build likely gets past s_550, since w_q now lies at 40 to 48 KB of the stream, w_o stays at 48 to 56 KB, and the w_down units over them load after the tail's projections. The check likely passes; bank sharing and the four lanes remain unread risks.

~~~text
tile_stack_falcon_t5_olmo_t5dec_b.py: 45 modules, 1592 lines
Relative error of output 0 in the simulator: 5.224e-03
Relative error of output 1 in the simulator: 6.659e-03
Relative error of output 2 in the simulator: 7.666e-03
Relative error of output 3 in the simulator: 8.632e-03
1 passed
~~~

The fix was run again with one part left out at a time (lines of the changed kernel):
- src/common/stream.py:26: needed; without it: E   KeyError: 40960
- src/t5enc/config.py:3: needed; without it: E   NameError: name 'UNIT' is not defined
- src/t5enc/config.py:13: not needed, the check passes without it.
- src/t5enc/config.py:15: needed; without it: E   concourse.bass_interp.DeadlockException: Deadlock detected!

What is left of the fix, which passes:

~~~diff
--- a/src/common/stream.py
+++ b/src/common/stream.py
@@ -23,6 +23,8 @@
         for key, source, cut, spot in loads:
             if spot == "rewind":
                 self.head, spot = 0, "stream"
+            elif isinstance(spot, int):
+                self.head, spot = spot, "stream"
             if len(source.shape) == 4:
                 self.weights[key] = self._unit(k, source, spot, skips)
                 continue
--- a/src/t5enc/config.py
+++ b/src/t5enc/config.py
@@ -1,6 +1,6 @@
 from src.common.dims import CORES, HEADS_DIM
 from src.common.shards import spec
-from src.common.stream import by_channel, by_row
+from src.common.stream import UNIT, by_channel, by_row
 TOKENS, BLOCKS, HEAD, HIDDEN = 768, 6, 64, 5120
 HEADS = HEADS_DIM // HEAD
 OWN_HIDDEN = HIDDEN // CORES
@@ -12,6 +12,7 @@
     w = lambda name: ins["t5enc_" + name]
     for name in ("w_q", "w_k", "w_v"):
         yield name, by_channel(w(name)), "tiles", "early"
+    yield "w_q", by_channel(w("w_q")), "tiles", 5 * UNIT
     yield "w_o", by_row(w("w_o")), "tiles", "stream"
     yield "w_gate", by_channel(w("w_gate")), "tiles", "rewind"
     yield "w_up", by_channel(w("w_up")), "tiles", "stream"
~~~

## Why

In src/t5enc/config.py, w_q goes first into "early" at WORK. The change moves one read of it, the query projection for chunk (0, 4), into tail_attention of src/t5enc/layer.py, emitted after main attention, whose s tiles (src/common/softmax.py) are written at WORK. The build deadlocked: s_550, at byte 83968 (WORK), waited while early_413 was live there. That early_413 is w_q, and that the PE order closes the cycle, is inferred; the printed message says neither. With w_q loaded again at 5 * UNIT of the stream, and read from there, the check passed; without that line it deadlocked.

In these runs, the build held when the w_q tile being read had its last reader emitted before main attention's s tiles, or lay on other bytes than they, and deadlocked when neither was so.

Read before the verdict: src/common/plan.py:1-80, src/common/stream.py:1-80, src/t5enc/config.py:1-34, src/common/arena.py:1-45, src/common/attention.py:1-60, src/common/softmax.py:1-40, docs/trainium-docs/programming-models/02-tile.md:46-68.
